# Will this change to a Trainium2 kernel pass its check?

The kernel runs 3 model parts in a row (f5, fnetb, gmlpl) on the 8 cores of one Trainium2 chip. It is written with Tile and Bass and kept as a source tree under src/, which a build step joins into one file. The check builds it, runs it in the instruction-level simulator with the race detector on, and compares the outputs with a reference. The source before the change passes.

## The change

~~~diff
--- a/src/common/exchange.py
+++ b/src/common/exchange.py
@@ -13,10 +13,11 @@
         buf = self.buffers[name]
         self.landed[name] = self.cc.wait_inc(self.sems[name], self.sent[name], acquire=[buf[:]], block_collective=first)
         return buf
-    def send(self, name, in_, pattern, **sizes):
-        self._send(name, [(self.buffers[name][:], in_, pattern)], "repeat", sizes)
-    def gather(self, name, in_, pattern, **sizes):
-        self.send(name, in_, pattern, **sizes)
+    def send(self, name, in_, pattern, rows=128):
+        buf = self.buffers[name]
+        self._send(name, [(buf[0:min(rows, buf.shape[0])], in_, pattern)], "repeat", {})
+    def gather(self, name, in_, pattern, rows=128):
+        self.send(name, in_, pattern, rows)
         return self.land(name)
     def send_packed(self, name, tile, n, w, sets=(0,), lo=0):
         buf, moves = self.buffers[name], []
@@ -26,9 +27,9 @@
                 a, b, at = max(lo, w * piece), min(hi, w * piece + w), n * piece + 32 * s
                 moves.append((buf[:, 2 * i:2 * i + 2, a - lo:b - lo], tile[at:at + 32, a - w * piece:b - w * piece], "R (p q) c -> S (R p) q c"))
         self._send(name, moves, "repeat", {"p": 16})
-    def gather_packed(self, name, *args):
+    def gather_packed(self, name, *args, first=False):
         self.send_packed(name, *args)
-        return self.land(name)
+        return self.land(name, first)
     def scatter(self, name, in_, first=False):
         flat = lambda t: t.rearrange("p a b -> p (a b)") if len(t.shape) == 3 else t
         self._send(name, [(flat(self.buffers[name][:]), flat(in_), "R (S p) f -> S (R p) f")], "rearrange", {})
--- a/src/common/ffn.py
+++ b/src/common/ffn.py
@@ -13,11 +13,15 @@
         self.xT = env.sb(f"{tag}_xT", [128, width // 128, 128])
         self.hid, self.hidT = env.sb(f"{tag}_hid", [128, hidden]), env.sb(f"{tag}_hidT", [128, hidden // 128, 128])
         self.turns, self.takers = 0, ("dve", "act")
-    def open_banks(self, up=True, down=True):
+    def open_up(self, bup):
+        env, n = self.env, len(self.banks) - 4
+        self.up_ps = [env.ps(f"{self.tag}_u{i}", self.banks[n + i]) for i in range(len(self.chunks))]
+        for ps, (at, size) in zip(self.up_ps, self.chunks):
+            packed.bias_first(self.nc, ps, self.G, size, self.H, bup, at)
+    def open_banks(self, down=True):
         env, tag, banks = self.env, self.tag, self.banks
         n = len(banks) - 4
         self.t_ps = [env.ps(f"{tag}_t{i}", banks[i], (128, 4, 128), BF) for i in range(n)]
-        self.up_ps = [env.ps(f"{tag}_u{i}", banks[n + i]) for i in range(len(self.chunks))] if up else []
         self.down_ps = env.ps(f"{tag}_d", banks[-1]) if down else None
         self.free = [None] * n
     def turn(self, s, src, blocks, out, tokens):
@@ -35,7 +39,7 @@
         mm = fill(self.env, busy, spare)
         if mm is not None and spare is not self.down_ps:
             s.ready(s.mark("pe", mm), spare)
-    def up(self, s, c, n_k, wup, bup, tokens):
+    def up(self, s, c, n_k, wup, tokens):
         at, size = self.chunks[c]
         s.need("pe", *tokens)
         mm = packed.rows_by_weight(self.nc, self.up_ps[c], self.G, size, self.H, pick(self.xT, self.G, self.W // 128), wup, n_k, at=at, opens=False)
@@ -46,16 +50,14 @@
         at, size = self.chunks[c]
         lo, cut, hi = at // 128, (at + size // 2) // 128, (at + size) // 128
         return [self.turn(s, self.hid, blocks, self.hidT, [token]) for blocks, token in zip((range(lo, cut), range(cut, hi)), (tokens[0], tokens[-1]))]
-    def ups(self, s, x, n_k, wup, bup, busy, spare):
+    def ups(self, s, x, n_k, wup, busy, spare):
         blocks = self.W // 128
         cut = (blocks + 1) // 2
-        for c, (at, size) in enumerate(self.chunks):
-            packed.bias_first(self.nc, self.up_ps[c], self.G, size, self.H, bup, at)
         ins = [self.turn(s, x, b, self.xT, []) for b in (range(0, cut), range(cut, blocks)) if len(b)]
         self.idle(s, busy, spare)
         gelu, outs = None, []
         for c in range(len(self.chunks)):
-            before, gelu = gelu, self.up(s, c, n_k, wup, bup, ins)
+            before, gelu = gelu, self.up(s, c, n_k, wup, ins)
             if c >= 1:
                 outs += self.turn_hidden(s, c - 1, before)
         s.ready(s.last("pe"), wup)
@@ -67,20 +69,20 @@
         s.need("pe", *turned)
         mm = packed.rows_by_weight(self.nc, self.down_ps, self.G, self.W, self.W, pick(self.hidT, self.G, self.H // 128), wdown, n_k, extra=extra, opens=False)
         s.mark("pe", mm)
-    def run(self, x, wup, bup, n_up, wdown, bdown, n_down, extra=None, busy=0):
+    def run(self, x, wup, n_up, wdown, bdown, n_down, extra=None, busy=0):
         self.open_banks()
-        tiles = [self.xT, self.hid, self.hidT, *self.t_ps, *self.up_ps, self.down_ps, x, bup, wdown, bdown, "ident", "zeros"]
+        tiles = [self.xT, self.hid, self.hidT, *self.t_ps, *self.up_ps, self.down_ps, x, wdown, bdown, "ident", "zeros"]
         with Section(self.env, self.tag, tiles) as s:
-            gelu, outs = self.ups(s, x, n_up, wup, bup, busy, self.down_ps)
+            gelu, outs = self.ups(s, x, n_up, wup, busy, self.down_ps)
             self.downs(s, gelu, outs, wdown, bdown, n_down, extra)
-    def run_in_two(self, x, wup, bup, n_up, wdown, bdown, n_down, busy=0):
+    def run_in_two(self, x, wup, n_up, wdown, bdown, n_down, busy=0):
         assert len(self.chunks) == 1
         self.open_banks(down=False)
         spare = self.env.ps("warm", BANK)
-        with Section(self.env, self.tag + "_up", [self.xT, self.hid, *self.t_ps, *self.up_ps, x, bup, "ident", "zeros"]) as s:
-            self.ups(s, x, n_up, wup, bup, busy, spare)
+        with Section(self.env, self.tag + "_up", [self.xT, self.hid, *self.t_ps, *self.up_ps, x, "ident", "zeros"]) as s:
+            self.ups(s, x, n_up, wup, busy, spare)
         yield
-        self.open_banks(up=False)
+        self.open_banks()
         self.takers, spare = ("act", "act"), self.env.ps("warm", BANK)
         with Section(self.env, self.tag + "_down", [self.hid, self.hidT, *self.t_ps, self.down_ps, wdown, bdown, "ident", "zeros"]) as s:
             self.downs(s, [None], [], wdown, bdown, n_down, busy=busy, spare=spare)
--- a/src/f5/block.py
+++ b/src/f5/block.py
@@ -29,6 +29,8 @@
     norm = norms.Norm(env, f"ln_{name}", group.G, W, C.EPS, banks["norm"])
     yield
     packed.rows_by_weight(nc, ps, group.G, W, W, lambda k: mixT[:, k, :], w["wo"], 8, opens=False)
+    core = ffn.Ffn(env, name, group.G, W, 2 * W, banks["ffn"])
+    core.open_up(w["bup"])
     yield
     nc.vector.tensor_tensor(tmp[:], ps[:, 0:W], mod["gate_a"][:], ALU.mult)
     nc.vector.tensor_tensor(x1[:], tmp[:], w[f"own_{name}"][:], ALU.add)
@@ -40,8 +42,7 @@
     h = env.sb(f"h_{name}", [128, W])
     norm.apply(x1[:], mod["scale"][:], mod["shift"][:], tmp[:], h[:])
     yield
-    core = ffn.Ffn(env, name, group.G, W, 2 * W, banks["ffn"])
-    weights = (w["wup"], w["bup"], 8, w["wdown"], w["bdown"], 16)
+    weights = (w["wup"], 8, w["wdown"], w["bdown"], 16)
     if group is C.LATE:
         core.run(h, *weights, busy=busy)
     else:
--- a/src/f5/config.py
+++ b/src/f5/config.py
@@ -21,7 +21,7 @@
 WUP = Blocks("wup", 8, HID, 1, "f5_mod", "f5_early")
 WDOWN = Blocks("wdown", 16, D, 4, "f5_front", "f5_early")
 WEIGHTS = [WO, WUP, WDOWN]
-BUFFERS = {"mod_rows": ([32, 512], F32), "mod_rest": ([32, 2, 512], F32), **{f"got{g}": ([128, 2, 128], BF) for g in range(3)},
+BUFFERS = {"mod_rows": ([32, 512], F32), "mod_rest": ([128, 2, 512], F32), **{f"got{g}": ([128, 2, 128], BF) for g in range(3)},
            **{f"y{g}_all": ([128, 2, 768], BF) for g in (2, 1)}}
 REST_BUFFERS = {"y_early_all": ([128, 2, 1024], BF), "y_late_end": ([128, 4, 256], BF)}
 PLAN = [
--- a/src/f5/layer.py
+++ b/src/f5/layer.py
@@ -23,6 +23,7 @@
     w = env.w
     q, k, v = heads
     qkv.fill(env, heads)
+    modulation.clear(env, ex)
     xT = [env.sb(f"xT{u}", [128, 8, 384]) for u in range(2)]
     stage, tables = front.run(env, xT), rope.tables(env, *w["rope"])
     sc = modulation.silu_column(env, w["cond"], lambda: next(stage))
@@ -114,7 +115,7 @@
     next(early)
     for which, name, bank in ((4, "scale", 5), (3, "shift", 6), (5, "gate_f", 3)):
         spread(C.EARLY, which, name, bank)
-    warm(env, 2, 2)
+    warm(env, 2)
     y_late = run_to_end(late)
     every = {s: ex.gather_packed(f"y{1 + s}_all", y_late, 64, 512, (s,)) for s in (1, 0)}
     for _ in range(2):
--- a/src/f5/modulation.py
+++ b/src/f5/modulation.py
@@ -53,6 +53,9 @@
     return mine
 def send(ex, mine):
     return ex.gather("mod_rows", mine[0:128:32, :], "R j c -> S (R j) c")
+def clear(env, ex):
+    for lo, hi in ((32, 64), (64, 128)):
+        env.nc.gpsimd.memset(ex["mod_rest"][lo:hi], 0.0)
 class Rest:
     def __init__(self, env, b):
         self.products = [Product(env, f"mod_ps_{i}", (4, 0)[i], which) for i, which in enumerate(REST)]
@@ -70,7 +73,7 @@
         for i, product in enumerate(self.products):
             high, low = pair(self.mine, i)
             env.nc.vector.tensor_tensor(low, product.ps[:], high, ALU.subtract)
-        return ex.gather("mod_rest", self.mine[0:128:32, :, :], "R j b c -> S (R j) b c")
+        return ex.gather("mod_rest", self.mine[0:128:32, :, :], "R j b c -> S (R j) b c", 32)
 def pair(tile, i):
     both = tile[:, i, :].bitcast(BF)
     return both[:, 0:512], both[:, 512:1024]
@@ -93,7 +96,7 @@
         for g in range(group.G):
             half, at = divmod(w * g, 512)
             j = 2 * REST[of].index(which) + half
-            mm = env.nc.tensor.matmul(ps[g * n:g * n + n, 0:w], env.consts.sum4[0:32, j:j + 1].to_broadcast([32, n]), part[:, at:at + w], start=i == 0, stop=i == 1)
+            mm = env.nc.tensor.matmul(ps[g * n:g * n + n, 0:w], env.consts.sum4[:, j:j + 1].to_broadcast([128, n]), part[:, at:at + w], start=i == 0, stop=i == 1)
     return mm
 def spread(env, rest, group, which, name, bank):
     ps, out = env.ps(f"{name}_ps_{group.name}", bank), env.fp(f"{name}_{group.name}", [128, group.W])
--- a/src/fnetb/ffn.py
+++ b/src/fnetb/ffn.py
@@ -4,7 +4,7 @@
 def run(env, ex, sub, g, x1, banks, aside=False, keep_warm=0, before=0):
     nc, w = env.nc, env.w
     tag = f"fn{sub}{g}"
-    every = ex.gather_packed(f"m{sub}_all{g}", x1, 64, C.W, (g,))
+    every = ex.gather_packed(f"m{sub}_all{g}", x1, 64, C.W, (g,), first=g == 1)
     yield
     block = split.block_in_steps if aside else split.block
     parts = yield from block(env, tag, every, w[f"wup{sub}"], w[f"bup_c{sub}"], w[f"wdown{sub}"], C.D, banks[0:4])
--- a/src/gmlpl/enter.py
+++ b/src/gmlpl/enter.py
@@ -12,7 +12,7 @@
         for g in range(4):
             left, right, lo, size = terms[g][i]
             env.nc.tensor.matmul(ps[32 * g:32 * g + 32, lo:lo + size], left, right, start=True, stop=True)
-    warm(env, 2)
+    warm(env, 1)
     norm = norms.Norm(env, "ln_in", 4, 256, C.EPS, 1, 3)
     norm.measure(ps[:, 0:256])
     norm.root()
--- a/src/gmlpl/spatial.py
+++ b/src/gmlpl/spatial.py
@@ -1,6 +1,6 @@
 from src.common import norms, packed
 from src.common.section import Section
-from src.common.warm import fill, warm
+from src.common.warm import fill
 from src.common.env import ACT, ALU, F32
 from src.gmlpl import config as C
 def begin(env, b, bside):
@@ -46,7 +46,6 @@
         nc.tensor.matmul(out[:, 0:C.T].rearrange("p (q t) -> p q t", q=2), k.ones[0:1, 0:128], bpos, start=True, stop=False)
         for q in range(2):
             nc.tensor.matmul(out[:, 0:C.T], b_s[:, 128 * c:128 * c + 128], wposT[:, q, :], start=False, stop=False)
-    warm(env, 4)
     mv = env.sb("side_mv", [128, 2, 2], F32)
     for q in range(2):
         nc.vector.bn_aggr(mv[:, q, :], ps[:, q, :, :].rearrange("p r s -> p (r s)"))
--- a/src/schedule.py
+++ b/src/schedule.py
@@ -29,7 +29,7 @@
                 fillers = (lambda: (next(early), fnetb_tables.affine(env, 0, "b", (4, 0)), warm(env, 3),
                                     fnetb_tables.affine(env, 1, "a", (2, 3)), warm(env, 7)), lambda: env.enter("f5_early"))
                 slot = lambda s: every[s // 2][:, s % 2, :]
-                warm(env, 6, 3)
+                warm(env, 3, 3)
                 begun = mixing.begin(env, 0, slot, every[1])
                 x, complete = fnetb.first(env, ex, slot, [every[1], every[0]], (late, 64, 512), begun, fillers)
                 early = run_to_end(early)
@@ -65,7 +65,6 @@
     next(gm)
     next(cold)
     folded.join("gate", w["gm_gate"][0])
-    warm(env, 4)
     next(hot)
     next(hot, None)
     f5.store_late(env, every, 0, ex.landed["h_all"])
~~~

## Review

The diff moves the up-projection bank opening in src/f5/block.py ahead of the norm, so the up banks of the f5 ffn now start earlier. What stands in src/f5/layer.py around the place where the change calls modulation.clear?

~~~text
$ cat -n src/f5/layer.py | sed -n '1,80p'
1	from src.common import norms
2	from src.common.env import ACT
3	from src.common.order import run as run_to_end
4	from src.common.stream import SHORT
5	from src.common.warm import warm
6	from src.fnetb import tables as fnetb_tables
7	from src.gmlpl import tables as gmlpl_tables
8	from src.f5.attention import Attention
9	from src.f5 import block, config as C, front, modulation, qkv, rope
10	BIASES = {"bo": "f5_b_o", "bup": "f5_b_up", "bdown": "f5_b_down"}
11	HEAD = [
12	    ("start", "x", lambda env: front.load(env, 0)), ("start", "cond", modulation.load), ("start", "x", lambda env: front.load(env, 1)),
13	    ("x0", "bmod", modulation.load_bias), ("x0", "m", lambda env: modulation.load_weights(env, 0, 1)), ("x0", "x", lambda env: front.load(env, 2, 3, 4)),
14	    ("x0", "rope", rope.load), ("x0", "x", lambda env: front.load(env, 5)), *(("x0", n, lambda env, n=n: qkv.load(env, n)) for n in "kqv"),
15	    ("x1", "bqkv", qkv.load_bias), ("x1", "m", lambda env: modulation.load_weights(env, 2, 5, 3, 4)), *C.WO.entries("f5_w_o"),
16	]
17	def loads(rows, tables):
18	    own = [(stage, f"own_{g.name}", lambda env, g=g: block.load_rows(env, g)) for stage, g in (("f5_qkv", C.LATE), ("f5_out", C.EARLY))]
19	    picks = ("f5_mod", "picks", lambda env: env.consts.load_picks(env))
20	    return [C.WUP.some("f5_w_up", (0, 1)), C.WUP.some("f5_w_up", (2, 3)), *rows[:8], picks, *tables, C.WUP.some("f5_w_up", (4, 5)),
21	            C.WUP.some("f5_w_up", (6, 7)), *rows[8:], own[0], C.WDOWN.some("f5_w_down", (0,)), C.WDOWN.some("f5_w_down", (1,), run=SHORT), C.WDOWN.some("f5_w_down", (2, 3), "f5_sent"), own[1]]
22	def head(env, ex, heads):
23	    w = env.w
24	    q, k, v = heads
25	    qkv.fill(env, heads)
26	    xT = [env.sb(f"xT{u}", [128, 8, 384]) for u in range(2)]
27	    stage, tables = front.run(env, xT), rope.tables(env, *w["rope"])
28	    sc = modulation.silu_column(env, w["cond"], lambda: next(stage))
29	    qkv.rows_of_ones(env, k)
30	    product = modulation.Product(env, "mod_ps", 1, modulation.FIRST, turned=True)
31	    product.bias(w["bmod"])
32	    rest = modulation.Rest(env, w["bmod"])
33	    mine = modulation.first(env, product, sc, w["wmod"])
34	    rows = modulation.send(ex, mine)
35	    for name in ("x1", "f5_mod"):
36	        env.enter(name)
37	    env.consts.pick(env)
38	    warm(env, 2, 6)
39	    next(stage)
40	    warm(env, 3, 6)
41	    next(stage)
42	    warm(env, 2, 6)
43	    next(stage)
44	    next(tables)
45	    warm(env, 2, 6)
46	    next(stage)
47	    warm(env, 3, 6)
48	    next(stage)
49	    warm(env, 2, 6)
50	    next(stage)
51	    warm(env, 2, 6)
52	    gain = modulation.gain_and_shift(env, rows)
53	    next(gain)
54	    tables, (g1, m0) = run_to_end(tables), run_to_end(gain)
55	    warm(env, 3, 6)
56	    wk = qkv.scale(env, "k", g1)
57	    projection = qkv.Projection(env, xT, *tables)
58	    k0 = projection.begin(wk, 0, 384)
59	    ck = qkv.column(env, "k", w["bqkv"], m0, 1)
60	    for name in ("f5_front", "f5_qkv"):
61	        env.enter(name)
62	    k1 = projection.begin(wk, 384, 768)
63	    projection.end(k0, ck, k)
64	    wq = qkv.scale(env, "q", g1)
65	    cq = qkv.column(env, "q", w["bqkv"], m0, 1)
66	    q1 = projection.begin(wq, 256, 512)
67	    projection.end(k1, ck, k)
68	    rest.weights(sc, w["wmod"])
69	    rest.take(env)
70	    wv = qkv.scale(env, "v", g1)
71	    values = qkv.Values(env, xT, v, wv, qkv.column(env, "v", w["bqkv"], m0, 1))
72	    values.first(2)
73	    q2 = projection.begin(wq, 512, 768)
74	    projection.end(q1, cq, q)
75	    rest = rest.send(env, ex)
76	    q0 = projection.begin(wq, 0, 256)
77	    projection.end(q2, cq, q)
78	    attention = Attention(env, *heads, values)
79	    projection.end(q0, cq, q, attention.start)
80	    return attention, rest
~~~

Lines 1 to 80 show the head's order, with rest.take at 69 and rest.send at 75, but they end before the spreads and the banks handed to the early and late blocks. What does the rest of src/f5/layer.py give as banks to the early and late blocks, and in what order do their steps, the spreads and the warm fillers come?

~~~text
$ cat -n src/f5/layer.py | sed -n '81,140p'
81	def run(env, ex):
82	    w = env.w
83	    heads = qkv.open_heads(env)
84	    attention, rest = head(env, ex, heads)
85	    env.enter("f5_att")
86	    mixed = attention.run()
87	    env.nc.scalar.activation(env.sb("table", [1, 8])[:], env.consts.zeros[0:1, 0:8], ACT.Gelu_apprx_tanh)
88	    got = {g: ex.scatter(f"got{g}", mixed[g][:]) for g in (1, 2)}
89	    sent = env.sb("sent", [16, 8])
90	    env.stream.hold(env.nc.gpsimd.tensor_copy(sent[:], mixed[2][0:16, 0, 0:8]))
91	    env.enter("f5_sent")
92	    got[0] = ex.scatter("got0", mixed[0][:])
93	    gmlpl_tables.mask(env, w["gm_pos"][0])
94	    mod = {"late": {}, "early": {}}
95	    def spread(group, which, name, bank):
96	        mod[group.name][name] = modulation.spread(env, rest, group, which, name, bank)
97	    late = block.run(env, C.LATE, [got[1], got[2]], mod["late"], w, dict(got=(0, 1), out=2, norm=None, ffn=(4, 5, 6, 3, 3, 7)), 3, 1,
98	                     lambda: (spread(C.LATE, 5, "gate_f", 7), warm(env, 6, 2)))
99	    early = block.run(env, C.EARLY, [got[0]], mod["early"], w, dict(got=(3,), out=1, norm=0, ffn=(5, 6, 2, 2, 2, 3)), 0, 3, lambda: warm(env, 6))
100	    next(late)
101	    spread(C.LATE, 2, "gate_a", 3)
102	    next(late)
103	    env.enter("f5_out")
104	    spread(C.LATE, 4, "scale", 4)
105	    spread(C.LATE, 3, "shift", 5)
106	    next(late)
107	    next(late)
108	    env.enter("f5_norm")
109	    next(late)
110	    env.consts.finish(env, w["late consts"])
111	    env.enter("f5_ffn")
112	    next(early)
113	    spread(C.EARLY, 2, "gate_a", 4)
114	    next(early)
115	    for which, name, bank in ((4, "scale", 5), (3, "shift", 6), (5, "gate_f", 3)):
116	        spread(C.EARLY, which, name, bank)
117	    warm(env, 2, 2)
118	    y_late = run_to_end(late)
119	    every = {s: ex.gather_packed(f"y{1 + s}_all", y_late, 64, 512, (s,)) for s in (1, 0)}
120	    for _ in range(2):
121	        next(early)
122	    w["ct"] = fnetb_tables.token_tables(env, w["ct_rows"])
123	    for sub in range(2):
124	        fnetb_tables.columns(env, sub, 1 + sub)
125	    fnetb_tables.affine(env, 0, "a", (4, 5))
126	    w["pos"] = gmlpl_tables.token_weights(env, *w["gm_pos"])
127	    return every, y_late, early
128	def send_late_end(ex, y_late):
129	    ex.gather_packed("y_late_end", y_late, 64, 512, (0, 1), 768)
130	def early_rows(env, y_early):
131	    norms.spread(env.nc, y_early, 4, (1, 2, 3))
132	def send_early(ex, y_early):
133	    ex.gather_packed("y_early_all", y_early, 32, 1024)
134	def store_late(env, every, s, behind=None):
135	    block.store(env, {1 + s: every[s][:]}, 0, 768, behind)
136	def store_rest(env, ex):
137	    block.store(env, {1 + s: ex["y_late_end"][:, 2 * s:2 * s + 2, :] for s in (0, 1)}, 768, 256)
138	    block.store(env, {0: ex["y_early_all"][:]}, 0, 1024)
~~~

Lines 97 to 99 give the late ffn banks (4, 5, 6, 3, 3, 7) and the early ffn banks (5, 6, 2, 2, 2, 3); lines 101 to 125 put spreads in banks 3, 4, 5 and 6 between steps and pass 1 + sub to fnetb_tables.columns. At which yield of src/f5/block.py is the moved open_up placed, and what stands between it and the ffn run?

~~~text
$ cat -n src/f5/block.py | sed -n '1,75p'
1	from src.common import ffn, norms, packed
2	from src.common.cores import own_rows
3	from src.common.env import ALU, BF
4	from src.common.warm import warm
5	from src.f5 import config as C
6	def load_rows(env, group):
7	    x = env.sb(f"x_{group.name}", [128, group.W])
8	    env.stream.load(x, own_rows(x, env.ins["f5_x"], group.first, group.n_sets, env.pid, group.G))
9	    return x
10	def turn_mix(env, group, g, got, mixT, bank):
11	    nc, ps = env.nc, env.ps(f"got_ps{g}_{group.name}", bank, (128, 2, 128), BF)
12	    for q in range(2):
13	        landed = nc.tensor.transpose(ps[:, q, :], got[:, q, :], env.consts.ident[:])
14	    out = mixT[:, :, 32 * g:32 * g + 32].rearrange("e r (p q) -> e q r p", q=2)
15	    (nc.scalar.copy if g or group is C.EARLY else nc.vector.tensor_copy)(out, ps[:].rearrange("e q (r p) -> e q r p", r=8))
16	    return landed
17	def run(env, group, got, mod, w, banks, before, busy, meanwhile):
18	    nc, n, W, name = env.nc, group.rows, group.W, group.name
19	    mixT = env.sb(f"mixT_{name}", [128, 8, n])
20	    for g, mine in enumerate(got):
21	        turn_mix(env, group, g, mine, mixT, banks["got"][g])
22	        if mine is not got[-1]:
23	            warm(env, 2, 3)
24	    ps = env.ps(f"o_ps_{name}", banks["out"])
25	    packed.bias_first(nc, ps, group.G, W, W, w["bo"])
26	    tmp, x1 = env.fp(f"tmp_{name}", [128, W]), env.fp(f"x1_{name}", [128, W])
27	    for tile in (tmp, x1):
28	        nc.vector.memset(tile[0:1, 0:1], 0.0)
29	    norm = norms.Norm(env, f"ln_{name}", group.G, W, C.EPS, banks["norm"])
30	    yield
31	    packed.rows_by_weight(nc, ps, group.G, W, W, lambda k: mixT[:, k, :], w["wo"], 8, opens=False)
32	    yield
33	    nc.vector.tensor_tensor(tmp[:], ps[:, 0:W], mod["gate_a"][:], ALU.mult)
34	    nc.vector.tensor_tensor(x1[:], tmp[:], w[f"own_{name}"][:], ALU.add)
35	    yield
36	    warm(env, before)
37	    norm.measure(x1[:])
38	    meanwhile()
39	    norm.root()
40	    h = env.sb(f"h_{name}", [128, W])
41	    norm.apply(x1[:], mod["scale"][:], mod["shift"][:], tmp[:], h[:])
42	    yield
43	    core = ffn.Ffn(env, name, group.G, W, 2 * W, banks["ffn"])
44	    weights = (w["wup"], w["bup"], 8, w["wdown"], w["bdown"], 16)
45	    if group is C.LATE:
46	        core.run(h, *weights, busy=busy)
47	    else:
48	        yield from core.run_in_two(h, *weights, busy)
49	    ps = core.down_ps
50	    yield
51	    nc.vector.tensor_tensor(tmp[:], ps[:, 0:W], mod["gate_f"][:], ALU.mult)
52	    y = env.sb(f"y_{name}", [128, W if group is C.LATE else C.D])
53	    nc.vector.tensor_tensor(y[:, 0:W], tmp[:], x1[:], ALU.add)
54	    return y
55	def store(env, sets, first, width, behind=None):
56	    for g, every in sets.items():
57	        rows = env.outs[0][256 * g:256 * g + 256, first:first + width].rearrange("(p q) c -> p q c", q=2)
58	        env.stream.store(rows, every, behind)
~~~

The layer lines pass bank numbers 4, 5 and 1 + sub to affine and columns after the early open. In src/fnetb/tables.py, which banks do columns and affine write?

~~~text
$ cat -n src/fnetb/tables.py | sed -n '1,60p'
1	from src.common.cores import own_rows
2	from src.common.env import BF
3	from src.common.stream import column, spread_row
4	from src.fnetb import config as C
5	def load_token_rows(env):
6	    out = []
7	    for name, key in (("ct_rows", "fnetb_cos_t"), ("st_rows", "fnetb_sin_t")):
8	        rows = env.sb(name, [64, C.T])
9	        env.stream.load(rows, own_rows(rows, env.ins[key], 0, 2, env.pid))
10	        out.append(rows)
11	    return out
12	def token_tables(env, loaded):
13	    nc = env.nc
14	    ct = env.sb("ct", [128, 4, 2, 64])
15	    ps = env.ps("ct_ps", 7, (128, 4, 2, 64), BF)
16	    for half, rows in enumerate(loaded):
17	        for s in range(4):
18	            first = 256 * (s // 2) + s % 2
19	            nc.tensor.transpose(ps[:, s, half, :], rows[:, first:first + 255:2], env.consts.ident[0:64, 0:64])
20	    nc.scalar.copy(ct[:, :, 0, :], ps[:, :, 0, :])
21	    nc.scalar.mul(ct[:, :, 1, :], ps[:, :, 1, :], -1.0)
22	    return ct
23	def affine(env, sub, norm, banks):
24	    for kind, bank in zip("gb", banks):
25	        env.w[f"{kind}{norm}{sub}"] = spread_row(env, f"{kind}_{norm}{sub}", env.w[f"row_{kind}{norm}{sub}"], {"a": 2, "b": 4}[norm], bank)
26	def columns(env, sub, bank):
27	    env.w[f"bup_c{sub}"] = column(env, f"bup_c{sub}", env.w[f"bup{sub}"], bank)
~~~

Line 27 of src/fnetb/tables.py hands bank to column from src/common/stream.py. src/f5/layer.py line 124 runs it with bank 2 after the early open_up at line 114, which also lies in bank 2, and before the ffn steps. Does column really open a PSUM tile in that bank?

~~~text
$ cat -n src/common/stream.py | sed -n '60,110p'
60	    def plan(self):
61	        return [(f"{self.name}.{i}", 2 * self.step * self.width, first, self.last) for i, first in enumerate(self.first)]
62	    def entries(self, key, engine=None):
63	        stages = list(dict.fromkeys(self.first))
64	        return [(stage, self.name, lambda env, stage=stage: self.load(env, env.ins[key], stage, engine)) for stage in stages]
65	    def some(self, key, tiles, stage=None, run=None):
66	        return stage or self.first[tiles[0]], self.name, lambda env: self.load(env, env.ins[key], tiles=tiles, run=run)
67	    def load(self, env, src, stage=None, engine=None, tiles=None, run=None):
68	        for i, first in enumerate(self.first):
69	            if i in tiles if tiles else stage in (None, first):
70	                lo, tile = 128 * self.step * i, env.sb(f"{self.name}.{i}", [128, self.step, self.width])
71	                rows = src[lo:lo + 128 * self.step, :].rearrange("(k p) n -> p k n", p=128)
72	                pieces, cut = [(tile[:], rows)], run or (RUN if 2 * self.width > RUN else None)
73	                if cut:
74	                    pieces = [(tile[:, k, :], rows[:, k, :]) for k in range(self.step)]
75	                env.stream.load(tile, pieces, engine and getattr(env.nc, engine), cut)
76	                self.tiles[i] = tile
77	        return self
78	    def __call__(self, k, col, width):
79	        return self.tiles[k // self.step][:, k % self.step, col:col + width]
80	def spread_row(env, name, row, groups, bank):
81	    width = row.view.shape[1] // groups
82	    t, ps, n = env.sb(name, [128, width]), env.ps(f"{name}_ps", bank), 128 // groups
83	    for g in range(groups):
84	        env.nc.tensor.matmul(ps[n * g:n * g + n, 0:width], row.ones(n), row(width * g, width), start=True, stop=True)
85	    env.nc.scalar.copy(t[:], ps[:, 0:width])
86	    return t
87	def column(env, name, row, bank):
88	    t, ps = env.sb(name, [128, 3], F32), env.ps(f"{name}_ps", bank)
89	    for c in range(3):
90	        env.nc.tensor.matmul(ps[:, c:c + 1], row(128 * c, 128), row.ones(1), start=True, stop=True)
91	    env.nc.scalar.copy(t[:], ps[:, 0:3])
92	    return t
~~~

The moved bias_first fills each up bank well before Ffn.ups, and src/f5/block.py lines 32 to 42 leave three yields in between. How does src/common/ffn.py cut the chunks and index the banks?

~~~text
$ cat -n src/common/ffn.py | sed -n '1,70p'
1	from src.common import packed
2	from src.common.env import ACT, BF
3	from src.common.section import Section
4	from src.common.warm import BANK, fill
5	def pick(xT, groups, blocks):
6	    n = 128 // groups
7	    return lambda k: xT[:, k % blocks, n * (k // blocks):n * (k // blocks) + n]
8	class Ffn:
9	    def __init__(self, env, tag, groups, width, hidden, banks):
10	        self.env, self.nc, self.tag, self.G, self.W, self.H = env, env.nc, tag, groups, width, hidden
11	        self.chunks = [(at, min(512, hidden - at)) for at in range(0, hidden, 512)]
12	        self.banks = banks
13	        self.xT = env.sb(f"{tag}_xT", [128, width // 128, 128])
14	        self.hid, self.hidT = env.sb(f"{tag}_hid", [128, hidden]), env.sb(f"{tag}_hidT", [128, hidden // 128, 128])
15	        self.turns, self.takers = 0, ("dve", "act")
16	    def open_banks(self, up=True, down=True):
17	        env, tag, banks = self.env, self.tag, self.banks
18	        n = len(banks) - 4
19	        self.t_ps = [env.ps(f"{tag}_t{i}", banks[i], (128, 4, 128), BF) for i in range(n)]
20	        self.up_ps = [env.ps(f"{tag}_u{i}", banks[n + i]) for i in range(len(self.chunks))] if up else []
21	        self.down_ps = env.ps(f"{tag}_d", banks[-1]) if down else None
22	        self.free = [None] * n
23	    def turn(self, s, src, blocks, out, tokens):
24	        i, engine = self.turns % len(self.t_ps), self.takers[self.turns % 2]
25	        self.turns += 1
26	        ps = self.t_ps[i]
27	        s.need("pe", self.free[i], *tokens)
28	        for j in blocks:
29	            mm = self.nc.tensor.transpose(ps[:, j - blocks.start, :], src[:, 128 * j:128 * j + 128], self.env.consts.ident[:])
30	        s.need(engine, s.mark("pe", mm))
31	        copy = self.nc.scalar.copy if engine == "act" else self.nc.vector.tensor_copy
32	        self.free[i] = s.mark(engine, copy(out[:, blocks.start:blocks.stop, :], ps[:, 0:len(blocks), :]))
33	        return self.free[i]
34	    def idle(self, s, busy, spare):
35	        mm = fill(self.env, busy, spare)
36	        if mm is not None and spare is not self.down_ps:
37	            s.ready(s.mark("pe", mm), spare)
38	    def up(self, s, c, n_k, wup, bup, tokens):
39	        at, size = self.chunks[c]
40	        s.need("pe", *tokens)
41	        mm = packed.rows_by_weight(self.nc, self.up_ps[c], self.G, size, self.H, pick(self.xT, self.G, self.W // 128), wup, n_k, at=at, opens=False)
42	        s.need("act", s.mark("pe", mm))
43	        cuts = (0, size // 2, size) if c == len(self.chunks) - 1 else (0, size)
44	        return [s.mark("act", self.nc.scalar.activation(self.hid[:, at + a:at + b], self.up_ps[c][:, a:b], ACT.Gelu_apprx_tanh)) for a, b in zip(cuts, cuts[1:])]
45	    def turn_hidden(self, s, c, tokens):
46	        at, size = self.chunks[c]
47	        lo, cut, hi = at // 128, (at + size // 2) // 128, (at + size) // 128
48	        return [self.turn(s, self.hid, blocks, self.hidT, [token]) for blocks, token in zip((range(lo, cut), range(cut, hi)), (tokens[0], tokens[-1]))]
49	    def ups(self, s, x, n_k, wup, bup, busy, spare):
50	        blocks = self.W // 128
51	        cut = (blocks + 1) // 2
52	        for c, (at, size) in enumerate(self.chunks):
53	            packed.bias_first(self.nc, self.up_ps[c], self.G, size, self.H, bup, at)
54	        ins = [self.turn(s, x, b, self.xT, []) for b in (range(0, cut), range(cut, blocks)) if len(b)]
55	        self.idle(s, busy, spare)
56	        gelu, outs = None, []
57	        for c in range(len(self.chunks)):
58	            before, gelu = gelu, self.up(s, c, n_k, wup, bup, ins)
59	            if c >= 1:
60	                outs += self.turn_hidden(s, c - 1, before)
61	        s.ready(s.last("pe"), wup)
62	        return gelu, outs
63	    def downs(self, s, gelu, outs, wdown, bdown, n_k, extra=None, busy=0, spare=None):
64	        turned = outs + self.turn_hidden(s, len(self.chunks) - 1, gelu)
65	        packed.bias_first(self.nc, self.down_ps, self.G, self.W, self.W, bdown)
66	        self.idle(s, busy, spare)
67	        s.need("pe", *turned)
68	        mm = packed.rows_by_weight(self.nc, self.down_ps, self.G, self.W, self.W, pick(self.hidT, self.G, self.H // 128), wdown, n_k, extra=extra, opens=False)
69	        s.mark("pe", mm)
70	    def run(self, x, wup, bup, n_up, wdown, bdown, n_down, extra=None, busy=0):
~~~

Whether a second tile in one bank waits, is refused or reads foreign bytes depends on how env.ps and warm place tiles. Where in src/ are ps, warm and its filler, and the packed bias_first defined?

~~~text
$ grep -rnE 'def (ps|sb|fp|warm|fill|bias_first|rows_by_weight|land|_send)\b|tile_pool|release\(|def tile' src
src/main.py:7:def tile_stack_f5_fnetb_gmlpl_kernel(tc, ins, outs):
src/common/warm.py:2:def warm(env, n, bank=BANK):
src/common/warm.py:5:def fill(env, n, ps):
src/common/arena.py:46:    def tile(self, name, shape, dtype):
src/common/packed.py:1:def rows_by_weight(nc, ps, groups, width, stride, lhs, rhs, n_k, bias=None, extra=None, at=0, ks=None, opens=True, closes=True):
src/common/packed.py:19:def bias_first(nc, ps, groups, width, stride, bias, at=0):
src/common/env.py:18:    def sb(self, name, shape, dtype=BF):
src/common/env.py:20:    def fp(self, name, shape):
src/common/env.py:22:    def ps(self, name, bank, shape=(128, 512), dtype=F32):
src/common/exchange.py:9:    def _send(self, name, transfers, how, sizes):
src/common/exchange.py:12:    def land(self, name, first=False):
src/f5/qkv.py:25:def fill(env, heads):
src/f5/qkv.py:44:    def tiles(self):
~~~

column does open a PSUM tile in the bank given, and chunks are cut in 512 columns, so with banks of six entries the early up tile sits in bank 2. How does env.ps in src/common/env.py place a bank's tile?

~~~text
$ cat -n src/common/env.py | sed -n '1,70p'
1	from concourse import mybir
2	BF, F32 = mybir.dt.bfloat16, mybir.dt.float32
3	ACT, ALU = mybir.ActivationFunctionType, mybir.AluOpType
4	class Env:
5	    def __init__(self, tc, ins, outs, arena):
6	        self.tc, self.nc, self.ins, self.outs, self.arena = tc, tc.nc, ins, outs, arena
7	        self.consts = self.stream = self.index = None
8	        self.loads, self.w = [], {}
9	    @property
10	    def pid(self):
11	        if self.index is None:
12	            self.index = self.nc.sync.partition_id()
13	        return self.index
14	    def enter(self, stage):
15	        for first, name, load in self.loads:
16	            if first == stage:
17	                self.w[name] = load(self)
18	    def sb(self, name, shape, dtype=BF):
19	        return self.arena.tile(name, shape, dtype)
20	    def fp(self, name, shape):
21	        return self.arena.tile(name, shape, F32)
22	    def ps(self, name, bank, shape=(128, 512), dtype=F32):
23	        return self.arena.bank(name, bank, shape, dtype)
~~~

The early generator has run four steps by src/f5/layer.py line 121, so its up step comes after the return at line 127. At which place in src/schedule.py is the next step of early taken, and which bank users stand before it?

~~~text
$ cat -n src/schedule.py | sed -n '1,75p'
1	from src.common import consts
2	from src.common.arena import Arena
3	from src.common.env import Env
4	from src.common.exchange import round_of
5	from src.common.order import run as run_to_end
6	from src.common.stream import Stream
7	from src.common.warm import warm
8	from src.f5 import config as f5_config, layer as f5
9	from src.fnetb import config as fnetb_config, layer as fnetb, mixing, tables as fnetb_tables
10	from src.gmlpl import config as gmlpl_config, layer as gmlpl, tables as gmlpl_tables
11	STAGES = ["start", "x0", "x1", "f5_mod", "f5_front", "f5_qkv", "f5_att", "f5_sent", "f5_out", "f5_norm", "f5_ffn",
12	          "fn0_mix", "fn0_ffn", "fn0_rest", "f5_early", "fn1_mix", "fn1_ffn", "fn1_early", "gm_in", "gm_mix", "gm_out", "end"]
13	LIMIT = 212800
14	def run(tc, ins, outs):
15	    plan = consts.PLAN + f5_config.PLAN + fnetb_config.PLAN + gmlpl_config.PLAN
16	    with tc.sbuf_pool(name="sbuf", bufs=1) as sbuf, tc.psum_pool(name="psum", bufs=1) as psum:
17	        env = Env(tc, ins, outs, Arena(sbuf, psum, plan, STAGES, LIMIT))
18	        env.stream = Stream(env)
19	        biases, norms = {**f5.BIASES, **fnetb.BIASES, **gmlpl.BIASES}, {**fnetb.NORM_ROWS, **gmlpl.NORM_ROWS}
20	        rows = [("f5_mod", name, lambda env, n=name: env.stream.row(n, env.ins[biases[n]])) for name in biases]
21	        rows += [("f5_qkv", f"row_{name}", lambda env, n=name: env.stream.row(n, env.ins[norms[n]])) for name in norms]
22	        late = [("f5_front", "late consts", lambda env: env.consts.late(env))]
23	        env.loads = f5.HEAD + f5.loads(rows, gmlpl.EARLY_LOADS) + late + fnetb.LOADS + gmlpl.LOADS + fnetb.LAST_LOADS
24	        with tc.manual_schedule():
25	            with round_of(env, {**f5_config.BUFFERS, **fnetb_config.FIRST_BUFFERS}) as ex:
26	                env.consts = consts.Consts(env, lambda: env.enter("start"))
27	                env.enter("x0")
28	                every, late, early = f5.run(env, ex)
29	                fillers = (lambda: (next(early), fnetb_tables.affine(env, 0, "b", (4, 0)), warm(env, 3),
30	                                    fnetb_tables.affine(env, 1, "a", (2, 3)), warm(env, 7)), lambda: env.enter("f5_early"))
31	                slot = lambda s: every[s // 2][:, s % 2, :]
32	                warm(env, 6, 3)
33	                begun = mixing.begin(env, 0, slot, every[1])
34	                x, complete = fnetb.first(env, ex, slot, [every[1], every[0]], (late, 64, 512), begun, fillers)
35	                early = run_to_end(early)
36	                begun, landed = mixing.begin(env, 1, x[0], x[1][0]), ex.landed["x1_all1"]
37	                complete()
38	                warm(env, 6)
39	            with round_of(env, {**f5_config.REST_BUFFERS, **fnetb_config.LAST_BUFFERS, **gmlpl_config.BUFFERS}) as ex:
40	                fnetb.resume(env, landed, "fn1_mix")
41	                tail(env, ex, mixing.run(env, 1, *x, begun), every, late, early)
42	def tail(env, ex, x1, every, late, early):
43	    env.enter("fn1_ffn")
44	    folded, w = gmlpl_tables.Folded(env, 1), env.w
45	    w["folded"] = folded
46	    hot, cold = fnetb.last(env, ex, 1, x1, (0, 1, 2, 3, 4)), fnetb.last(env, ex, 0, x1, (5, 6, 0, 1, 5))
47	    next(hot)
48	    next(cold)
49	    f5.early_rows(env, early)
50	    fnetb.resume(env, ex.landed["m1_all1"], "fn1_early")
51	    warm(env, 4)
52	    fnetb_tables.affine(env, 1, "b", (3, 4))
53	    gmlpl_tables.norms(env, (5, 6))
54	    folded.scale("side", w["gm_side"][0])
55	    folded.join("side", w["gm_side"][0])
56	    folded.side_bias(*w["gm_side"], 3)
57	    warm(env, 8)
58	    next(hot)
59	    next(cold)
60	    f5.send_early(ex, early)
61	    fnetb.resume(env, ex.landed["m1_got1q0"], "gm_in")
62	    folded.scale("gate", w["gm_gate"][0], by_act=True)
63	    y1 = next(hot)
64	    gm = gmlpl.run(env, ex, y1, cold)
65	    next(gm)
66	    next(cold)
67	    folded.join("gate", w["gm_gate"][0])
68	    warm(env, 4)
69	    next(hot)
70	    next(hot, None)
71	    f5.store_late(env, every, 0, ex.landed["h_all"])
72	    next(gm)
73	    folded.gate_bias(*w["gm_gate"], 7)
74	    next(cold)
75	    next(gm)
~~~

The tile method that the search listed at src/common/arena.py line 46 serves env.sb, and env.ps calls bank of the same arena. Do its lines place a second tile over a live one?

~~~text
$ cat -n src/common/arena.py | sed -n '1,75p'
1	import random
2	from concourse import mybir
3	ALIGN = 32
4	BANK = 2048
5	SEEDS = 60
6	def haste(placed, at, size, a, b):
7	    cost = 0
8	    for lo, hi, x, y in placed:
9	        if lo < at + size and at < hi:
10	            gap = a - y if y < a else x - b
11	            cost += {1: 8, 2: 3, 3: 1}.get(gap, 0)
12	    return cost
13	def fit(plan, stages, order, limit):
14	    placed, out, total = [], {}, 0
15	    for i in order:
16	        name, size, first, last = plan[i]
17	        a, b = stages.index(first), stages.index(last)
18	        size, at = -(-size // ALIGN) * ALIGN, 0
19	        for lo, hi, x, y in sorted(placed):
20	            if x <= b and a <= y and lo < at + size and at < hi:
21	                at = hi
22	        if at + size > limit:
23	            return None
24	        total += haste(placed, at, size, a, b)
25	        placed.append((at, at + size, a, b))
26	        out[name] = at
27	    return total, out
28	def solve(plan, stages, limit):
29	    assert len({e[0] for e in plan}) == len(plan), "two entries share a name"
30	    assert all(stages.index(a) <= stages.index(b) for _, _, a, b in plan), "an entry ends before it starts"
31	    fits = []
32	    for seed in range(SEEDS):
33	        rnd = random.Random(seed)
34	        weight = [e[1] * (1 + (0.5 * rnd.random() if seed else 0)) for e in plan]
35	        fits.append(fit(plan, stages, sorted(range(len(plan)), key=lambda i: -weight[i]), limit))
36	    fits = [f for f in fits if f]
37	    assert fits, f"no fit within {limit}; bytes per stage: {peaks(plan, stages)}"
38	    return min(fits, key=lambda f: f[0])[1]
39	def peaks(plan, stages):
40	    return {s: sum(size for _, size, a, b in plan if stages.index(a) <= i <= stages.index(b)) for i, s in enumerate(stages)}
41	class Arena:
42	    def __init__(self, sbuf, psum, plan, stages, limit):
43	        self.sbuf, self.psum = sbuf, psum
44	        self.offsets = solve(plan, stages, limit)
45	        self.sizes = {name: size for name, size, _, _ in plan}
46	    def tile(self, name, shape, dtype):
47	        words = 1
48	        for n in shape[1:]:
49	            words *= n
50	        size = words * mybir.dt.size(dtype)
51	        assert size <= self.sizes[name], f"{name}: {size} bytes, {self.sizes[name]} planned"
52	        return self.sbuf.tile(shape, dtype, name=name, offset=self.offsets[name])
53	    def bank(self, name, first, shape=(128, 512), dtype=mybir.dt.float32):
54	        return self.psum.tile(list(shape), dtype, name=name, offset=first * BANK)
~~~

src/common/arena.py line 54 places each PSUM tile at bank times 2048 in one pool, with no check of its own. So line 112's early got tile lands in bank 3 over the late u1 tile opened at line 102. In lib/concourse, which lines decide what a tile at a taken offset does with the former tile?

~~~text
$ grep -rnE 'manual_schedule|[Oo]verlap.*(tile|offset|slot|pool)|used after|after (it was |being )?releas|[Dd]eadlock|released_tile|auto_release|implicit.*release' lib/concourse
(library or docs, not printed)
~~~

The search listed the scheduler's deadlock exception in lib/concourse/tile_scheduler.py lines 119 to 146 and manual_schedule in lib/concourse/tile_rust.pyi line 667, not the rule for a taken offset. What do the docs pages say on a tile at an explicit offset whose former tile is still to be used?

~~~text
$ grep -rnE 'offset=|[Oo]verlap|[Dd]eadlock|last (use|access|read)|released|cycle of|still (in use|live|to be)' docs
(library or docs, not printed)
~~~

The docs search pointed to docs/trainium-docs/programming-models/02-tile.md line 48: tiles at explicit offsets may overlap, and a new tile's first write is held for earlier-written tiles; the printed line breaks off before it defines the end of that hold. The earlier note on line 112 was wrong, since the late ffn runs at line 109. What result does the check give for the bank 2 overlap?

## Verdict

1. The change opens the up tiles and their bias matmuls in block step 2 (open_up, after the wo matmuls), where Ffn.run or run_in_two opened them right before use.
2. Late: chunks of 512 columns (ffn.py 11) take banks 6 and 3 as needed. Layer lines 104 and 105 use banks 4 and 5, line 98 uses 7 and 2, and line 109 runs the late ffn before early uses bank 3 at 112. The default bank of warm at block line 36 was not read and stays open.
3. Early: banks (5, 6, 2, 2, 2, 3) put the asserted single up tile in bank 2. It is opened and written at layer line 114. Line 121 makes steps 3 and 4; the up matmuls and gelu come with the fifth step, schedule.py line 29.
4. Between them, layer line 124 calls columns(env, 1, 2), and stream.py 88 to 91 opens a tile in bank 2, with matmuls on the tensor engine. Before, the early up tile was opened in step 5, after that tile's copy.
5. Now the column's first matmul waits for the up tile's users, likely by 02-tile.md line 48. These include the up matmuls, which stand later on the same engine in the written order that tc.manual_schedule() (schedule.py line 24) keeps, so neither can go. This weighs most: a cycle.
6. Still open: the exchange edits (first on land, fewer rows, 128-row sums over mod_rest), the zero fill, the earlier tile calls for the Ffn tiles and the shortened warm fillers.

Forecast: deadlock.

## The check

~~~text
tile_stack_f5_fnetb_gmlpl.py: 34 modules, 1787 lines
E   concourse.bass_interp.DeadlockException: Deadlock detected!
E   Tile bup_c1_ps_1517 (needed by I-1518, InstMatmult from src/common/stream.py:90) is waiting for a slot of tag 'offset=4096 bytes=2048 bufs=1 align_bytes=32' of pool 'psum' (bufs=1); all of that tag's slots are held by early_u0_1428.
E   If the tiles on a line above must be live at the same time, raise bufs= for their tag or give some of them another tag.
E   If tiles on the same bytes must be live at the same time, give one of them other bytes, for example with offset= or a larger ring window.
Core 0 deadlocked waiting for tile slot bup_c1_ps_1517 (space=PSUM, bytes=262144, tag=Some("offset=4096 bytes=2048 bufs=1 align_bytes=32_psum_98")) in I-1518
(cores stuck: [0]; every core's waits and its program are in check.log)
1 failed
~~~

## Finding the cause

The check named bup_c1_ps waiting on early_u0 in bank 2: a cycle of the tile slots. Another bank 2 tile written by the tensor engine between layer line 114 and the early up step would close the same cycle. Which calls in src/ open PSUM tiles, and in which banks do mixing, token_weights and warm open theirs?

~~~text
$ grep -rnE '\.ps\(|BANK|def (token_weights|begin|first)\b' src
src/gmlpl/tables.py:19:def token_weights(env, w, b):
src/gmlpl/tables.py:21:    ps = env.ps("wpos_ps", 6, (128, 2, 2, 128), BF)
src/gmlpl/tables.py:33:        self.env, self.nc, ps = env, env.nc, env.ps("gm_cols", bank, (128, 2, 8))
src/gmlpl/tables.py:54:        ps = self.env.ps("side_b_ps", bank, (1, C.MINE))
src/gmlpl/tables.py:62:        ps = self.env.ps("gate_b_ps", bank, (128, 3))
src/gmlpl/leave.py:13:    banks = [env.ps(f"y2_ps{i}", 3 + i) for i in range(2)]
src/gmlpl/enter.py:9:    ps = env.ps("in_ps", 0)
src/gmlpl/spatial.py:6:def begin(env, b, bside):
src/gmlpl/spatial.py:42:    ps = env.ps("side_back", 6, (128, 2, 8, 6))
src/gmlpl/spatial.py:44:    mixed = [env.ps(f"mixed_ps{c}", 3 + c) for c in range(3)]
src/common/warm.py:1:BANK = 7
src/common/warm.py:2:def warm(env, n, bank=BANK):
src/common/warm.py:4:        fill(env, n, env.ps("warm", bank))
src/common/arena.py:4:BANK = 2048
src/common/arena.py:54:        return self.psum.tile(list(shape), dtype, name=name, offset=first * BANK)
src/common/split.py:12:        self.ps = [self.env.ps(f"{self.tag}_ps{i}", bank) for i, bank in enumerate(self.banks[:n])]
src/common/stream.py:82:    t, ps, n = env.sb(name, [128, width]), env.ps(f"{name}_ps", bank), 128 // groups
src/common/stream.py:88:    t, ps = env.sb(name, [128, 3], F32), env.ps(f"{name}_ps", bank)
src/common/ffn.py:4:from src.common.warm import BANK, fill
src/common/ffn.py:18:        self.up_ps = [env.ps(f"{self.tag}_u{i}", self.banks[n + i]) for i in range(len(self.chunks))]
src/common/ffn.py:24:        self.t_ps = [env.ps(f"{tag}_t{i}", banks[i], (128, 4, 128), BF) for i in range(n)]
src/common/ffn.py:25:        self.down_ps = env.ps(f"{tag}_d", banks[-1]) if down else None
src/common/ffn.py:81:        spare = self.env.ps("warm", BANK)
src/common/ffn.py:86:        self.takers, spare = ("act", "act"), self.env.ps("warm", BANK)
src/common/norms.py:26:        ps = self.env.ps(f"{self.tag}_ps", self.bank, (128, 6 * self.G + 6))
src/fnetb/mixing.py:6:def begin(env, sub, every, tile):
src/fnetb/mixing.py:7:    ps, ct, uT = [env.ps(f"u_ps{sub}{i}", i, (128, 3, 128)) for i in range(2)], env.w["ct"], env.sb(f"uT{sub}", [128, 6, 128])
src/fnetb/mixing.py:19:    out, ready = env.ps(f"y_ps{sub}", 2), []
src/fnetb/layer.py:14:def first(env, ex, every, tiles, own, begun, meanwhile):
src/fnetb/tables.py:15:    ps = env.ps("ct_ps", 7, (128, 4, 2, 64), BF)
src/fnetb/ffn.py:13:    ps = env.ps(f"{tag}_down", banks[4])
src/f5/front.py:21:    ps = env.ps("x_t", 2 + i % 2, (128, 8, 128), BF)
src/f5/rope.py:22:    ps = env.ps("cs_t", 5, (64, 6, 128), BF)
src/f5/rope.py:32:            ps = env.ps(f"cs_{i}{u}", (5, 6, 7, 5)[2 * i + u])
src/f5/block.py:11:    nc, ps = env.nc, env.ps(f"got_ps{g}_{group.name}", bank, (128, 2, 128), BF)
src/f5/block.py:24:    ps = env.ps(f"o_ps_{name}", banks["out"])
src/f5/attention.py:17:        self.s_ps = [env.ps(f"s_ps{i}", 2 * i, (128, 2, 512)) for i in range(2)]
src/f5/attention.py:79:        self.e_ps = [env.ps(f"e_ps{i}", 4 + i, (128, 2, 256)) for i in range(2)]
src/f5/attention.py:80:        self.m_ps, self.o_ps = env.ps("m_ps", 6, (1, 2, 128)), env.ps("o_ps", 7)
src/f5/qkv.py:16:    nc, at, ps, col = env.nc, 128 * "qkv".index(name), env.ps(f"c_ps_{name}", bank, (128, 1)), env.fp(f"c_{name}", [128, 1])
(50 lines in all)
~~~

The early up step is taken by the fillers of fnetb.first, per src/schedule.py lines 29 and 34. Which banks does src/fnetb/layer.py hand out and in which order does it call the first filler?

~~~text
$ cat -n src/fnetb/layer.py | sed -n '1,75p'
1	from src.common.order import run as run_to_end
2	from src.fnetb import config as C, ffn, mixing, tables
3	BIASES = {"bup0": "fnetb_b_m0up", "bdown0": "fnetb_b_m0down", "bup1": "fnetb_b_m1up", "bdown1": "fnetb_b_m1down"}
4	NORM_ROWS = {f"{kind}{norm}{sub}": f"fnetb_{kind}_{norm}{sub}" for sub in range(2) for norm in "ab" for kind in "gb"}
5	LOADS = [
6	    C.COS_D.some("fnetb_cos_d", (0,)), C.SIN_D.some("fnetb_sin_d", (0,)), ("f5_out", "ct_rows", tables.load_token_rows),
7	    C.COS_D.some("fnetb_cos_d", (1,)), C.SIN_D.some("fnetb_sin_d", (1,)),
8	    *C.WUP[0].entries("fnetb_w_m0up"), *C.WDOWN[0].entries("fnetb_w_m0down"), *C.WUP[1].entries("fnetb_w_m1up"),
9	]
10	LAST_LOADS = C.WDOWN[1].entries("fnetb_w_m1down")
11	def resume(env, landed, stage):
12	    env.stream.hold(landed)
13	    env.enter(stage)
14	def first(env, ex, every, tiles, own, begun, meanwhile):
15	    resume(env, ex.landed["y2_all"], "fn0_mix")
16	    x1 = mixing.run(env, 0, every, tiles, own, begun)
17	    env.enter("fn0_ffn")
18	    env.x_next = env.sb("x_next", [64, C.D])
19	    one, two = ffn.run(env, ex, 0, 1, x1, (0, 3, 2, 1, 4), keep_warm=7, before=2), ffn.run(env, ex, 0, 0, x1, (5, 6, 0, 1, 5), keep_warm=5, before=2)
20	    next(one)
21	    next(two)
22	    meanwhile[0]()
23	    resume(env, ex.landed["m0_all1"], "fn0_rest")
24	    for stage in (one, two):
25	        next(stage)
26	    got = {1: next(one), 0: next(two)}
27	    meanwhile[1]()
28	    return (lambda s: got[s // 2][:, s % 2, :], list(got.values()), (env.x_next, 64, C.D)), lambda: [run_to_end(stage) for stage in (one, two)]
29	def last(env, ex, g, x1, banks):
30	    return ffn.run(env, ex, 1, g, x1, banks, aside=g == 0, keep_warm=5 * g, before=2 * g)
31	def end(stage):
32	    run_to_end(stage)
33	def store_set(env, ex, g):
34	    ffn.store(env, ex, g)
~~~

src/schedule.py line 33 runs mixing.begin before the fillers can take the early up step. Which PSUM banks does src/fnetb/mixing.py open in begin and run?

~~~text
$ cat -n src/fnetb/mixing.py | sed -n '1,60p'
1	from src.common import norms, packed
2	from src.common.section import Section, claim
3	from src.common.warm import warm
4	from src.fnetb import config as C
5	HALVES = ((0, 1, 2, 6, 7, 8), (3, 4, 5, 9, 10, 11))
6	def begin(env, sub, every, tile):
7	    ps, ct, uT = [env.ps(f"u_ps{sub}{i}", i, (128, 3, 128)) for i in range(2)], env.w["ct"], env.sb(f"uT{sub}", [128, 6, 128])
8	    claim(env, uT[0:1, 0, 0:1], uT[0:1, 3, 0:1])
9	    with Section(env, f"mixing{sub}_1", [*ps, ct, tile]) as s:
10	        for half in range(2):
11	            for j in range(3):
12	                f = 128 * (3 * half + j)
13	                for slot in (2, 3):
14	                    mm = env.nc.tensor.matmul(ps[half][:, j, :], every(slot)[:, f:f + 128], ct[:, slot].rearrange("p h i -> p (h i)"), start=j == 0 and slot == 2, stop=False)
15	        s.mark("pe", mm)
16	    return ps, uT
17	def products(env, sub, every, tiles, own, begun):
18	    nc, w, ident, (ps, uT) = env.nc, env.w, env.consts.ident, begun
19	    out, ready = env.ps(f"y_ps{sub}", 2), []
20	    with Section(env, f"mixing{sub}", [uT, *ps, out, w["ct"], w["cd"], w["sd"], own[0], *tiles[1:], "ident"]) as s:
21	        for half in range(2):
22	            for j in range(3):
23	                f = 128 * (3 * half + j)
24	                for slot in (0, 1):
25	                    angles = w["ct"][:, slot].rearrange("p h i -> p (h i)")
26	                    mm = nc.tensor.matmul(ps[half][:, j, :], every(slot)[:, f:f + 128], angles, start=False, stop=slot == 1 and j == 2)
27	            engine, copy = (("act", nc.scalar.copy), ("dve", nc.vector.tensor_copy))[half]
28	            s.need(engine, s.mark("pe", mm))
29	            ready.append(s.mark(engine, copy(uT[:, 3 * half:3 * half + 3, :], ps[half][:])))
30	        lhs = lambda k: uT[:, k % 6, 64 * (k // 6):64 * (k // 6) + 64]
31	        residual = lambda g: packed.picks(ident, own[0], *own[1:], range(64), C.W * g, C.W)
32	        for half, ks in enumerate(HALVES):
33	            s.need("pe", ready[half])
34	            mm = packed.rows_by_weight(nc, out, C.G, C.W, C.W, lhs, packed.two(w["cd"], w["sd"], 6), 12, ks=ks,
35	                                       extra=residual if half else None, opens=not half, closes=bool(half))
36	        s.mark("pe", mm)
37	    return out
38	def run(env, sub, every, tiles, own, begun):
39	    ps, w = products(env, sub, every, tiles, own, begun), env.w
40	    norm = norms.Norm(env, f"ln_a{sub}", 2, C.W, C.EPS, keep_warm=6)
41	    norm.measure(ps[:, 0:C.W])
42	    norm.root()
43	    x1 = env.sb(f"m_rows{sub}", [128, C.W])
44	    norm.apply(ps[:, 0:C.W], w[f"ga{sub}"][:], w[f"ba{sub}"][:], env.fp(f"fn_tmp{sub}", [128, C.W])[:], x1[:])
45	    return x1
~~~

The env.sb calls for the Ffn tiles of the early block now come sooner than before the change. Does the plan in src/f5/config.py reserve early_xT, early_hid, early_hidT and the late ones by those names?

~~~text
$ grep -rnE '_xT|_hid|_hidT|early_|late_' src/f5/config.py
26:REST_BUFFERS = {"y_early_all": ([128, 2, 1024], BF), "y_late_end": ([128, 4, 256], BF)}
43:    ("y1_all", 3072, "start", "gm_in"), ("y2_all", 3072, "start", "gm_in"), ("y_late_end", 2048, "fn1_mix", "gm_in"), ("y_early_all", 4096, "fn1_mix", "gm_in"),
~~~

src/fnetb/mixing.py line 19 opens y_ps0 in bank 2, and src/fnetb/layer.py line 22 runs the early up step after it, so bank 2 would block a second time. Does src/common/norms.py open a bank by default, which would rule out bank 4 as the early up tile's new place?

~~~text
$ cat -n src/common/norms.py | sed -n '1,70p'
1	from src.common.env import ALU
2	from src.common.warm import warm
3	class Norm:
4	    def __init__(self, env, tag, groups, width, eps, bank=None, keep_warm=0, before=0):
5	        self.env, self.nc, self.tag, self.G, self.bank = env, env.nc, tag, groups, bank
6	        self.before, self.behind = before, keep_warm
7	        self.apart = env.fp(f"{tag}_ap", [128, groups + 1, 6])
8	        floor(env.nc, self.apart[:, groups, :], eps * width * (groups if bank is None else 1))
9	    def measure(self, src):
10	        nc, k, apart = self.nc, self.env.consts, self.apart
11	        if self.bank is None:
12	            nc.vector.bn_stats(apart[:, 0, :], src)
13	            have = 1
14	            for n in (64, 32)[:self.G // 2]:
15	                for at in range(0, 128, n):
16	                    other = at ^ n
17	                    nc.vector.tensor_copy(apart[at:at + n, have:2 * have, :], apart[other:other + n, 0:have, :])
18	                have *= 2
19	            warm(self.env, self.before + self.behind)
20	            self.all = apart[:].rearrange("p g s -> p (g s)")
21	            return
22	        own = self.env.fp(f"{self.tag}_st", [128, 1, 6])
23	        nc.vector.bn_stats(own[:, 0, :], src)
24	        nc.vector.tensor_tensor(apart[:, 0:self.G, :], k.apart, own[:].to_broadcast([128, self.G, 6]), ALU.mult)
25	        warm(self.env, self.before)
26	        ps = self.env.ps(f"{self.tag}_ps", self.bank, (128, 6 * self.G + 6))
27	        nc.tensor.matmul(ps[:], k.same_row, apart[:].rearrange("p g s -> p (g s)"), start=True, stop=True)
28	        warm(self.env, self.behind)
29	        self.all = ps[:]
30	    def root(self):
31	        self.mv = self.env.fp(f"{self.tag}_mv", [128, 2])
32	        self.nc.vector.bn_aggr(self.mv[:], self.all)
33	        rstd(self.env, self.mv[:, 1:2])
34	    def center(self, out, src):
35	        self.nc.vector.tensor_scalar(out, src, self.mv[:, 0:1], self.mv[:, 1:2], ALU.subtract, ALU.mult)
36	    def apply(self, src, gain, bias, tmp, out):
37	        self.nc.vector.scalar_tensor_tensor(tmp, src, self.mv[:, 0:1], gain, ALU.subtract, ALU.mult)
38	        self.nc.vector.scalar_tensor_tensor(out, tmp, self.mv[:, 1:2], bias, ALU.mult, ALU.add)
39	def spread(nc, rows, groups, act=(2,)):
40	    n, w = 128 // groups, rows.shape[1] // groups
41	    for g in range(1, groups):
42	        copy = nc.scalar.copy if g in act else nc.vector.tensor_copy
43	        copy(rows[0:n, w * g:w * g + w], rows[n * g:n * g + n, 0:w])
44	def floor(nc, slot, eps):
45	    nc.vector.memset(slot, 0.0)
46	    nc.vector.memset(slot[:, 2:3], eps)
47	def rstd(env, var):
48	    env.nc.gpsimd.tensor_tensor(var, var, env.consts.minus_half[0:var.shape[0], 0:var.shape[1]], ALU.pow)
49	def plan(tag, groups, first, last):
50	    return [(f"{tag}_st", 32, first, last), (f"{tag}_ap", 24 * groups + 24, first, last), (f"{tag}_mv", 32, first, last)]
~~~

The tile search in src/f5/config.py showed no Ffn entry by those names. For which stages does the plan in that file hold the xT, hid and hidT tiles that the change now allocates earlier?

~~~text
$ cat -n src/f5/config.py | sed -n '1,60p'
1	from src.common import ffn, norms
2	from src.common.cores import EIGHT
3	from src.common.env import BF, F32
4	from src.common.stream import Blocks
5	T, D, HID, HEADS, DH = 768, 1024, 2048, 2, 64
6	EPS = 1e-6
7	SHARDS = {
8	    "f5_cond": (None, EIGHT), "f5_w_mod": (EIGHT, None),
9	    "f5_w_q": (None, EIGHT), "f5_w_k": (None, EIGHT), "f5_w_v": (None, EIGHT),
10	    "f5_b_q": (EIGHT,), "f5_b_k": (EIGHT,), "f5_b_v": (EIGHT,),
11	}
12	class Group:
13	    def __init__(self, name, first, n_sets):
14	        self.name, self.first, self.n_sets = name, first, n_sets
15	        self.slots = 2 * n_sets
16	        self.rows = 32 * n_sets
17	        self.G = 128 // self.rows
18	        self.W = D // self.G
19	LATE, EARLY = Group("late", 1, 2), Group("early", 0, 1)
20	WO = Blocks("wo", 8, D, 4, "f5_mod", "f5_ffn")
21	WUP = Blocks("wup", 8, HID, 1, "f5_mod", "f5_early")
22	WDOWN = Blocks("wdown", 16, D, 4, "f5_front", "f5_early")
23	WEIGHTS = [WO, WUP, WDOWN]
24	BUFFERS = {"mod_rows": ([32, 512], F32), "mod_rest": ([128, 2, 512], F32), **{f"got{g}": ([128, 2, 128], BF) for g in range(3)},
25	           **{f"y{g}_all": ([128, 2, 768], BF) for g in (2, 1)}}
26	REST_BUFFERS = {"y_early_all": ([128, 2, 1024], BF), "y_late_end": ([128, 4, 256], BF)}
27	PLAN = [
28	    ("condr", 256, "start", "f5_front"), ("cond_t", 512, "start", "f5_front"), ("cond_s", 512, "start", "f5_front"),
29	    ("cond_c", 32, "start", "f5_qkv"), ("bmod", 2048, "start", "f5_qkv"), ("mod_mine", 2048, "start", "f5_front"),
30	    ("mod_mine_b", 4096, "f5_mod", "f5_qkv"), ("vT0", 768, "f5_qkv", "f5_att"), ("vT1", 768, "f5_qkv", "f5_att"), ("mod_rows", 2048, "start", "f5_qkv"), ("mod_rest", 4096, "start", "f5_ffn"),
31	    ("mod_c", 64, "f5_mod", "f5_qkv"), ("mod1", 32, "f5_mod", "f5_qkv"), ("mod0", 32, "f5_mod", "f5_qkv"),
32	    ("x_st0", 96, "start", "f5_qkv"), ("x_st1", 96, "start", "f5_qkv"), ("x_mv0", 32, "start", "f5_qkv"), ("x_mv1", 32, "start", "f5_qkv"),
33	    ("xhat0", 2048, "x0", "f5_mod"), ("xhat1", 2048, "x0", "f5_mod"), ("xT0", 6144, "x0", "f5_att"), ("xT1", 6144, "x0", "f5_att"),
34	    ("bqkv", 768, "start", "f5_qkv"), ("c_q", 32, "f5_mod", "f5_qkv"), ("c_k", 32, "f5_mod", "f5_qkv"), ("c_v", 32, "f5_mod", "f5_att"),
35	    ("cs", 768, "start", "f5_qkv"), ("csT", 1536, "f5_mod", "f5_qkv"), ("rope", 768, "f5_mod", "f5_qkv"),
36	    ("rope_f", 1536, "start", "f5_qkv"), ("cosT", 1536, "f5_mod", "f5_qkv"), ("sinT", 1536, "f5_mod", "f5_qkv"),
37	    ("rope_c0", 768, "f5_qkv", "f5_qkv"), ("rope_c1", 768, "f5_qkv", "f5_qkv"),
38	    ("rope_s0", 768, "f5_qkv", "f5_qkv"), ("rope_s1", 768, "f5_qkv", "f5_qkv"),
39	    *((f"q_a{_h}{_g}", 512, "x1", "f5_att") for _h in range(2) for _g in range(3)),
40	    ("k_a0", 1536, "x1", "f5_att"), ("k_a1", 1536, "x1", "f5_att"),
41	    ("v_a", 1568, "x1", "f5_att"), ("neg_m", 32, "f5_att", "f5_att"),
42	    ("p0", 9216, "f5_att", "f5_att"), ("p1", 9216, "f5_att", "f5_att"), ("rec", 64, "f5_att", "f5_att"), ("sent", 32, "f5_att", "f5_att"),
43	    ("y1_all", 3072, "start", "gm_in"), ("y2_all", 3072, "start", "gm_in"), ("y_late_end", 2048, "fn1_mix", "gm_in"), ("y_early_all", 4096, "fn1_mix", "gm_in"),
44	]
45	for _g, _b in ((LATE, "f5_ffn"), (EARLY, "f5_early")):
46	    _n, _w = _g.name, _g.W
47	    PLAN += [(f"gate_a_{_n}", 4 * _w, "f5_att", _b), (f"gate_f_{_n}", 4 * _w, "f5_att", _b), (f"scale_{_n}", 4 * _w, "f5_att", _b), (f"shift_{_n}", 4 * _w, "f5_att", _b), (f"x_{_n}", 2 * _w, "f5_qkv" if _g is LATE else "f5_sent", _b),
48	             (f"mixT_{_n}", 16 * _g.rows, "f5_out", "f5_out" if _g is LATE else "f5_ffn"), (f"tmp_{_n}", 4 * _w, "f5_out", _b),
49	             (f"x1_{_n}", 4 * _w, "f5_out", _b), (f"h_{_n}", 2 * _w, "f5_out", _b),
50	             (f"y_{_n}", 2 * _w if _g is LATE else 2 * D, "f5_ffn", "gm_in")]
51	    PLAN += norms.plan(f"ln_{_n}", _g.G, "f5_out", _b) + ffn.plan(_n, _w, 2 * _w, "f5_out", _b)
52	for _g in range(3):
53	    PLAN += [(f"mix{_g}", 512, "f5_att", "f5_out"), (f"got{_g}", 512, "start", "f5_out" if _g else "f5_ffn")]
54	PLAN += [(f"x{_i}", 2048, "start" if _i < 2 else "x0", "f5_mod") for _i in range(6)]
55	PLAN += [(f"wmod{_m}", 2048, "start" if _m < 2 else "x0", "f5_mod" if _m < 2 else "f5_qkv") for _m in range(6)]
56	PLAN += [(f"w{_n}", 2048, "x0", "f5_qkv") for _n in "kqv"] + [(f"w{_n}_m{_i}", 1024, "f5_qkv", "f5_att") for _n in "kqv" for _i in range(2)]
57	for _w in WEIGHTS:
58	    PLAN += _w.plan()
~~~

The docs search pointed to docs/trainium-docs/programming-models/02-tile.md line 48, of which the end was cut. Is a tile at a taken offset ordered by allocation or by first write, and until when is the former tile held?

~~~text
$ cat -n docs/trainium-docs/programming-models/02-tile.md | sed -n '44,75p'
(library or docs, not printed)
~~~

The list of PSUM tiles in src/ was cut at 40 of 50 lines, with the opens of src/f5/modulation.py not among them. Which banks does src/f5/modulation.py use, and when does spread let go of its bank?

~~~text
$ cat -n src/f5/modulation.py | sed -n '50,115p'
50	    product.weights(sc, w)
51	    mine = env.fp("mod_mine", [128, 512])
52	    env.nc.scalar.copy(mine[:], product.ps[:])
53	    return mine
54	def send(ex, mine):
55	    return ex.gather("mod_rows", mine[0:128:32, :], "R j c -> S (R j) c")
56	def clear(env, ex):
57	    for lo, hi in ((32, 64), (64, 128)):
58	        env.nc.gpsimd.memset(ex["mod_rest"][lo:hi], 0.0)
59	class Rest:
60	    def __init__(self, env, b):
61	        self.products = [Product(env, f"mod_ps_{i}", (4, 0)[i], which) for i, which in enumerate(REST)]
62	        for product in self.products:
63	            product.bias(b)
64	            product.one(4)
65	    def weights(self, sc, w):
66	        for product in self.products:
67	            product.weights(sc, w)
68	    def take(self, env):
69	        self.mine = env.fp("mod_mine_b", [128, 2, 512])
70	        for i, product in enumerate(self.products):
71	            env.nc.scalar.copy(pair(self.mine, i)[0], product.ps[:])
72	    def send(self, env, ex):
73	        for i, product in enumerate(self.products):
74	            high, low = pair(self.mine, i)
75	            env.nc.vector.tensor_tensor(low, product.ps[:], high, ALU.subtract)
76	        return ex.gather("mod_rest", self.mine[0:128:32, :, :], "R j b c -> S (R j) b c", 32)
77	def pair(tile, i):
78	    both = tile[:, i, :].bitcast(BF)
79	    return both[:, 0:512], both[:, 512:1024]
80	def vector(out, m):
81	    return out[:].rearrange("p k (m h) -> p m h k", m=2)[:, m]
82	def gain_and_shift(env, rows):
83	    nc, both, ps = env.nc, env.fp("mod_c", [128, 4, 4]), env.ps("mod_c_ps", 1, (128, 4, 32))
84	    for k in range(4):
85	        nc.tensor.transpose(ps[:, k, :], rows[:, k:512:4], env.consts.ident_f[0:32, 0:32])
86	    yield
87	    nc.vector.tensor_reduce(both[:], ps[:].rearrange("p k (r j) -> p k j r", j=4), mybir.AxisListType.X, ALU.add)
88	    g1, m0 = env.fp("mod1", [128, 8]), env.sb("mod0", [128, 8])
89	    nc.vector.tensor_scalar(g1[:].rearrange("p (h k) -> p h k", h=2), vector(both, 1), 1.0, None, ALU.add)
90	    nc.vector.tensor_copy(m0[:].rearrange("p (h k) -> p h k", h=2), vector(both, 0))
91	    return g1, m0
92	def spread_matmuls(env, ps, rest, group, which):
93	    n, w = group.rows, group.W
94	    of = next(i for i, two in enumerate(REST) if which in two)
95	    for i, part in enumerate(pair(rest, of)):
96	        for g in range(group.G):
97	            half, at = divmod(w * g, 512)
98	            j = 2 * REST[of].index(which) + half
99	            mm = env.nc.tensor.matmul(ps[g * n:g * n + n, 0:w], env.consts.sum4[:, j:j + 1].to_broadcast([128, n]), part[:, at:at + w], start=i == 0, stop=i == 1)
100	    return mm
101	def spread(env, rest, group, which, name, bank):
102	    ps, out = env.ps(f"{name}_ps_{group.name}", bank), env.fp(f"{name}_{group.name}", [128, group.W])
103	    spread_matmuls(env, ps[:], rest, group, which)
104	    env.nc.scalar.copy(out[:], ps[:, 0:group.W])
105	    return out
~~~

02-tile.md line 48 answers the order question: the first write on shared bytes waits for the last use of tiles written earlier. norms.py opens a bank where one is given, and modulation.spread copies its bank out in the same call, so bank 4 is free from layer line 114 if affine moves. Does moving the early up tile to bank 4 clear the cycle?

The message names bup_c1_ps at offset 4096, bank 2, waiting for early_u0. The change made block.py call open_up in step 2, so src/f5/layer.py line 114 writes the early bias into bank 2. Line 124 (columns with bank 2, stream.py 90) then writes a new tile there, which waits for early_u0's last use. That use, the up matmuls and gelu, comes only with the fifth early step, in the filler at schedule.py line 29, so the earlier matmul waits for later instructions. mixing.py line 19 opens y_ps0 in bank 2 before that step too and would block next. Bank 4 is last used by spread at line 113 before the open; between it and the fifth early step, affine at line 125 is the one user of bank 4 in the lines read, and is moved to bank 3.

~~~diff
--- a/src/f5/layer.py
+++ b/src/f5/layer.py
@@ -97,7 +97,7 @@
         mod[group.name][name] = modulation.spread(env, rest, group, which, name, bank)
     late = block.run(env, C.LATE, [got[1], got[2]], mod["late"], w, dict(got=(0, 1), out=2, norm=None, ffn=(4, 5, 6, 3, 3, 7)), 3, 1,
                      lambda: (spread(C.LATE, 5, "gate_f", 7), warm(env, 6, 2)))
-    early = block.run(env, C.EARLY, [got[0]], mod["early"], w, dict(got=(3,), out=1, norm=0, ffn=(5, 6, 2, 2, 2, 3)), 0, 3, lambda: warm(env, 6))
+    early = block.run(env, C.EARLY, [got[0]], mod["early"], w, dict(got=(3,), out=1, norm=0, ffn=(5, 6, 4, 4, 4, 3)), 0, 3, lambda: warm(env, 6))
     next(late)
     spread(C.LATE, 2, "gate_a", 3)
     next(late)
@@ -123,7 +123,7 @@
     w["ct"] = fnetb_tables.token_tables(env, w["ct_rows"])
     for sub in range(2):
         fnetb_tables.columns(env, sub, 1 + sub)
-    fnetb_tables.affine(env, 0, "a", (4, 5))
+    fnetb_tables.affine(env, 0, "a", (3, 5))
     w["pos"] = gmlpl_tables.token_weights(env, *w["gm_pos"])
     return every, y_late, early
 def send_late_end(ex, y_late):
~~~

The build likely gets past the slot of bup_c1_ps and finds no tile cycle in bank 4, since its next tile, affine b, follows the early up step. The kernel then likely passes. The exchange edits, with first on land and the 128-row sums, remain the main doubt.

~~~text
tile_stack_f5_fnetb_gmlpl.py: 34 modules, 1787 lines
Relative error of output 0 in the simulator: 2.362e-03
Relative error of output 1 in the simulator: 4.553e-03
Relative error of output 2 in the simulator: 6.138e-03
1 passed
~~~

The fix was run again with one part left out at a time (lines of the changed kernel):
- src/f5/layer.py:100: needed; without it: E   concourse.bass_interp.DeadlockException: Deadlock detected!
- src/f5/layer.py:126: needed; without it: E   concourse.bass_interp.DeadlockException: Deadlock detected!

## Why

The changed src/f5/block.py calls open_up in step 2, so early_u0 gets its bias in bank 2 at the second next(early) in src/f5/layer.py. Its up matmuls and gelu follow in the fifth step, in the filler in src/schedule.py. Between them columns is to write bup_c1_ps in bank 2, and the build stopped with that tile waiting for the slot held by early_u0. With early_u0 in bank 4 and the affine pair (4, 5) changed to (3, 5), the kernel passed; leaving out either edit brought a deadlock, whose printed line names no tile. That y_ps0 would block bank 2 next was not isolated.

In these runs, a deadlock came when another tile was to be written in early_u0's bank between its bias and its up matmuls, and the versions that passed had no such tile there.

Read before the verdict: src/f5/layer.py:1-80, src/f5/layer.py:81-140, src/f5/block.py:1-75, src/fnetb/tables.py:1-60, src/common/stream.py:60-110, src/common/ffn.py:1-70, src/common/env.py:1-70, src/schedule.py:1-75, src/common/arena.py:1-75.
